# Will this change to a Trainium2 kernel pass its check?

The kernel runs 3 model parts in a row (falcon, hunyuan, whisper) on the 8 cores of one Trainium2 chip. It is written with Tile and Bass and kept as a source tree under src/, which a build step joins into one file. The check builds it, runs it in the instruction-level simulator with the race detector on, and compares the outputs with a reference. The source before the change passes.

## The change

~~~diff
--- a/src/common/layout.py
+++ b/src/common/layout.py
@@ -32,7 +32,7 @@
     wmod01=R2, bm01r=R2 + 11264, wqkv=R2 + 16896, bqkvr=R2 + 28512, cond=R2 + 29568, hrows=R2 + 29920,
     bqkv=R2 - 1056, sq=R2 - 1568, ss=R2 - 1184, hT=R2, zn=R2 + 30048, wmod2=R3, z=R3 + 5632,
     w_o=R1, w_cq=R0, w_co=R2, qT=R4, kT=R4 + 3072, V=R4 + 6144, pt=R4 + 8288, mix=R4 + 22112,
-    memx=R3 + 9856, wckv=R5 + 8192,
+    memx=R0 + 8128, wckv=R5 + 8192,
     wmod345=R0, p=R4, cpt=R4 + 4096, mix2=R4 + 7168, mix2T=R4 + 9984, q2=R4 + 12096, x2b=R4 + 13632, csq=R4 + 15744,
     qc=R5, cT=R5 + 3072, x2rows=R5 + 5184, rall=R5 + 8000, x2tok=R5 + 11072, cAll=R3,
     w_up=R1, part=R1 + 16896, w_down=R0, gate=R0 + 16896, hid=R0 + 22528,
@@ -44,7 +44,6 @@
     condT=(5,), modps=(6, 7, 3), b01ps=(5,), bqkvps=(6,), turnh=(4,), turnv=(6,),
     tp=(4, 5, 6, 7),
     se=(0, 1, 2, 0, 1, 5), s=(0, 1), st=(2, 4), row=(7,), pv=(6,),
-    ttp=(0, 1), kv=(4, 5), tkn=(6,),
     xot=(1, 2), mxt=(3,), acc=(0, 1, 2),
     cacc=(0, 1), cs=(3, 4, 7, 3, 0, 1, 4, 7), css=(2,), ctp=(5,), cpv=(6,), m2t=(2,), coacc=(0, 1, 7),
     mean=(3,), var=(4,), gps=(5, 6, 5), bps=(7,), xps=(6, 7),
@@ -81,7 +80,7 @@
     _apart("hunyuan's first weights beside falcon's down phase", down + FALCON_KEPT + first)
     x = [(FALCON["outbuf"], FALCON["outbuf"] + 24 * KB)]
     x.append((FALCON["outbuf"] + 24 * KB, FALCON["outbuf"] + 32 * KB))
-    norm = _of(HUNYUAN, hT=16896, zn=4096, z=4224, wmod2=5632, w_o=30976, memx=4096, wckv=5632, qT=8288)
+    norm = _of(HUNYUAN, hT=16896, zn=4096, z=4224, wmod2=5632, w_o=30976, wckv=5632, qT=8288)
     first = [span for span in first if span[1] <= R2 + 29920]
     first = [span for span in first if span[0] >= R2 + 16896 or span[1] <= R2]
     _apart("hunyuan's x beside its first stages", x + norm + first + EARLY + HUNYUAN_KEPT)
--- a/src/falcon/down.py
+++ b/src/falcon/down.py
@@ -48,7 +48,7 @@
     def plan(rank):
         return [Move.of(ALL_ENGINES if i == 1 else NEAR_ENGINES, part[:], [(rank ^ i, k.recv[s][:, i - 1, :])])]
     lag = 3.0 if s < NS - 1 else 16.0
-    c = k.send(name + ".send", lambda: k.exchange.deliver(plan, "all", [k.recv[s][:, i - 1, :]]), [b], 8, lag)
+    k.sent[s, i] = c = k.send(name + ".send", lambda: k.exchange.deliver(plan, "all", [k.recv[s][:, i - 1, :]]), [b], 8, lag)
     add = lambda: nc.vector.tensor_tensor(rest[:], rest[:], k.recv[s][:, i - 1, :], ALU.add)
     return op(name + ".add", {"dve": (dve_us(DC), add)}, [c, *waits], 50 + s)
 def plan_down(k, s):
@@ -57,7 +57,7 @@
     add = lambda: nc.vector.tensor_tensor(rest[:], k.x2[s][:], k.b_down[:], ALU.add)
     k.down_base[s] = got = k.ops(tag)(f"{tag}.base", {"dve": (0.6, add)}, [k.hid_ready[s][0]], 50 + s)
     for i, bank in ((1, "acc"), (2, "s0"), (3, "acc")):
-        k.down_added[s] = got = _plan_for_peer(k, s, i, bank, rest, [got])
+        got = _plan_for_peer(k, s, i, bank, rest, [got])
     return _plan_own(k, s, "s1", rest, [got])
 def make_outbuf(k):
     k.outbuf = [Rows(k.at("outbuf", [P, 8, DC], BF, f"outbuf{s}", plus=8 * s * KB)) for s in range(NS)]
--- a/src/falcon/plan.py
+++ b/src/falcon/plan.py
@@ -51,7 +51,7 @@
     tiles = receive()
     k.exchange.open(Block([*k.recv, *k.outbuf, *tiles], 3 * NS + NS + 1 + len(tiles)))
     loaded = k.load("guest", *plan_first(), [k.up_read[3][3]], prio=70)
-    k.here, k.stored, k.down_base, k.down_pe, k.down_added = {}, {}, {}, {}, {}
+    k.here, k.stored, k.down_base, k.down_pe, k.sent = {}, {}, {}, {}, {}
     for s in range(NS):
         plan_gather(k, s, plan_down(k, s))
         if s < NS - 1:
--- a/src/hunyuan/ahead.py
+++ b/src/hunyuan/ahead.py
@@ -3,9 +3,11 @@
 from src.hunyuan.attention import alloc_attention, max_of, scores_of
 from src.hunyuan.config import D, E, KT, NT, SL
 from src.common.weights import rows_along, rows_apart
-from src.hunyuan.cross import plan_text
+from src.hunyuan.cross import (
+    alloc_text, plan_text, text_bias, text_gain, text_gained, text_kv, text_turn, text_turned,
+)
 from src.hunyuan.mod import matvec_steps, mod_finish, plan_wmod, silu_steps
-from src.hunyuan.oproj import square
+from src.hunyuan.oproj import load_own_rows, square
 from src.hunyuan.qkv import (
     alloc_heads, alloc_norm, alloc_stats, ln_apply, qk_out, qk_turn, qkv_bias, qkv_matmul, rms_apply, rms_scale,
     stats_steps, turn_steps,
@@ -53,8 +55,31 @@
             done = op(f"{tag}.{n}.out", {engine: (us_out, out)}, [first], 4, closes=[first], scope="h_" + tag)
             turned[t0 // 2].append(done)
     projected = plan_qkv(k, f, op, turned, bias)
-    return plan_loads(k, f, turned[NT // 2 - 1], projected)
-def plan_loads(k, f, turned, projected):
+    settled = f.settle("settle_parts", "all", f.sent[3, 3], 8.0, 8.5)
+    last, text = plan_loads(k, f, turned[NT // 2 - 1], projected, settled)
+    plan_text_kv(k, op, text, settled)
+    return last
+def plan_text_kv(k, op, loaded, settled):
+    at = lambda name, engine, us, emit, deps, prio, **kw: op(
+        f"h_text.{name}", {engine: (us, emit)}, deps, prio, scope="h_text", **kw)
+    memory = at("alloc", "dve", 0.1, lambda: alloc_text(k), [settled], 4)
+    turned, normed = [], []
+    for g in range(2):
+        tp = Later(lambda: k.bank("tp", [128, 4, 256], BF, name="ttp"))
+        a = at(f"turn{g}", "pe", 0.55, lambda g=g, tp=tp: text_turn(k, g, tp.open()), [loaded, memory], 59, opens="tp")
+        turned.append(at(f"turned{g}", "dve", 0.65, lambda g=g, tp=tp: text_turned(k, g, tp), [a], 5, closes=[a]))
+    for i in range(2):
+        kv, cell = Later(lambda: k.bank("tp", [128, 2, SL], F32, name="kv")), {}
+        def scale(i=i, cell=cell):
+            cell["ss"] = rms_scale(k, k.kz[i][:])
+        a = at(f"kv{i}", "pe", 1.45, lambda i=i, kv=kv: text_kv(k, i, kv.open()), turned, 59, opens="tp")
+        b = at(f"bias{i}", "dve", 0.6, lambda i=i, kv=kv: text_bias(k, i, kv), [a], 5, closes=[a])
+        c = at(f"rms{i}", "act", 0.9, scale, [b], 5)
+        normed.append(at(f"norm{i}", "dve", 0.3, lambda i=i, cell=cell: rms_apply(k, k.kz[i][:], cell["ss"], k.kn[i][:]), [c], 5))
+    tq = Later(lambda: k.bank("tp", [128, 2, 2, 128], BF, name="tkn"))
+    a = at("gain", "pe", 0.3, lambda: text_gain(k, tq.open()), normed, 59, opens="tp")
+    at("gained", "act", 0.75, lambda: text_gained(k, tq), [a], 5, closes=[a])
+def plan_loads(k, f, turned, projected, settled):
     def w_o():
         k.wo = square(k, "w_o", lambda src: rows_along(src, KT))
         k.stream.section("w_o", [k.wo.loads()])
@@ -69,13 +94,14 @@
         k.stream.section("w_co", [k.wco.loads()])
     def text():
         k.stream.section("text", [plan_text(k)])
-    last = f.stored[2][1]
+    last, ops = f.stored[2][1], {}
     for name, size, emit, free in (
-        ("small", 0.6, small, [f.down_pe[3, 2]]), ("w_o", 4.0, w_o, []), ("text", 1.2, text, [f.down_added[3]]),
+        ("small", 0.6, small, [f.down_pe[3, 2]]), ("text", 1.2, text, []), ("w_o", 4.0, w_o, []),
+        ("own_rows", 0.3, lambda: load_own_rows(k, k.nc.sync), [settled]),
         ("w_cq", 4.0, w_cq, [*turned, f.down_pe[3, 0]]), ("w_co", 4.0, w_co, [projected]),
     ):
-        last = f.load("h_" + name, size, emit, [last, *free], prio=61)
-    return last
+        last = ops[name] = f.load("h_" + name, size, emit, [last, *free], prio=61)
+    return last, ops["text"]
 def plan_qkv(k, f, op, turned, bias):
     def alloc():
         alloc_norm(k)
--- a/src/hunyuan/cross.py
+++ b/src/hunyuan/cross.py
@@ -7,7 +7,7 @@
 from src.common.tensor import accumulate, chain, turn
 from src.common.weights import rows_along
 from src.hunyuan.config import D, D_TXT, E, H, HALF, KT, M_TXT, OWN, SL
-from src.hunyuan.qkv import by_head, rms_apply, rms_scale
+from src.hunyuan.qkv import by_head
 def plan_text(k):
     k.memx = k.at("memx", [128, 2, D_TXT], BF)
     k.wckv = k.at("wckv", [128, 2, 8, SL], BF)
@@ -15,35 +15,28 @@
         Load(k.memx, [(k.memx[:], k.ins["mem"].rearrange("(t p) n -> p t n", p=128))]),
         Load(k.wckv, [(k.wckv[:, i, :, :], rows_along(k.ins[n], 8)) for i, n in enumerate(("w_ck", "w_cv"))]),
     ]
+def text_turn(k, g, tp):
+    mem = lambda kk: [k.memx[:, i, 4 * g + kk::8] for i in range(2)]
+    turn_chunks(k.nc, tp, range(4), mem, k.ident)
+def text_turned(k, g, tp):
+    copy(k.nc, DVE, k.memT[:, 4 * g:4 * g + 4, :], tp[:])
+def text_kv(k, i, kv):
+    chain(k.nc, kv[:], [(k.memT[:, kt, block(i)], k.wckv[:, :, kt, :]) for kt in range(8)])
+def text_bias(k, i, kv):
+    nc = k.nc
+    nc.vector.tensor_tensor(k.kz[i][:], by_head(kv[:, 0, :]), by_head(k.bckv[:, 0:SL]), ALU.add)
+    nc.vector.tensor_tensor(k.vc[:, i, :, 0:E], by_head(kv[:, 1, :]), by_head(k.bckv[:, SL:2 * SL]), ALU.add)
+def text_gain(k, tq):
+    turn(k.nc, [(tq[0:E, h, i, :], k.kn[i][:, h, :]) for i in range(2) for h in range(2)], k.ident)
+def text_gained(k, tq):
+    scale(k.nc, ACT, k.kc[0:E, :, :].rearrange("p h (i k) -> p h i k", i=2), tq[0:E, :, :, :], k.gk[0:E, 1:2])
+def alloc_text(k):
+    k.memT = k.keep("memT", [128, 8, M_TXT], BF, "early")
+    k.kz, k.kn = ([k.keep(f"{name}{i}", [128, 2, E], dtype, "early") for i in range(2)] for name, dtype in (("kz", F32), ("kn", BF)))
+    k.kc = k.keep("kc", [128, 2, M_TXT], BF, "early")
+    k.vc = k.keep("vc", [128, 2, 2, E + 1], BF, "early")
+    k.nc.vector.memset(k.vc[:, :, :, E:E + 1], 1.0)
 @scoped
-def text_turn(k):
-    nc = k.nc
-    k.memT = k.keep("memT", [128, 8, M_TXT], BF, "early")
-    for g in range(2):
-        tp = k.bank("ttp", [128, 4, 256], BF)
-        mem = lambda kk: [k.memx[:, i, 4 * g + kk::8] for i in range(2)]
-        turn_chunks(nc, tp, range(4), mem, k.ident)
-        copy(nc, DVE, k.memT[:, 4 * g:4 * g + 4, :], tp[:])
-@scoped
-def text_kv(k, i):
-    nc = k.nc
-    kv = k.bank("kv", [128, 2, SL], F32)
-    chain(nc, kv[:], [(k.memT[:, kt, block(i)], k.wckv[:, :, kt, :]) for kt in range(8)])
-    z = k.z.next()
-    kv = kv[:].rearrange("p a (h e) -> p (a h) e", e=E)
-    nc.vector.tensor_tensor(z[:], kv, by_head(k.bckv[:]), ALU.add)
-    nc.gpsimd.tensor_copy(k.vc[:, i, :, 0:E], z[:, 2:4, :])
-    k.kz[i] = z
-@scoped
-def text_norm(k, i):
-    k.kn[i], z = k.keep(f"kn{i}", [128, 2, E], BF, "early"), k.kz[i][:, 0:2, :]
-    rms_apply(k, z, rms_scale(k, z), k.kn[i][:])
-@scoped
-def text_gain(k):
-    nc = k.nc
-    tq = k.bank("tkn", [128, 2, 2, 128], BF)
-    turn(nc, [(tq[0:E, h, i, :], k.kn[i][:, h, :]) for i in range(2) for h in range(2)], k.ident)
-    scale(nc, ACT, k.kc[0:E, :, :].rearrange("p h (i k) -> p h i k", i=2), tq[0:E, :, :, :], k.gk[0:E, 1:2])
 def text_share(k):
     k.exchange.broadcast(k.Kall[0:E], k.kc[0:E], repeat="R p h k -> S p R h k")
     k.exchange.broadcast(k.Vall[:], k.vc[:], repeat="R p t h e -> S p R t h e")
--- a/src/hunyuan/plan.py
+++ b/src/hunyuan/plan.py
@@ -7,13 +7,12 @@
 from src.hunyuan.config import D, E, H, HALF, HID, HT, KT, M_TXT, NT, OWN, SL
 from src.hunyuan.context import warm_pe
 from src.hunyuan.cross import (
-    alloc_cross, co_part, cq_group, cq_norm, cross_scores, cross_turn, cross_values, text_gain, text_kv,
-    text_norm, text_share, text_turn, turn_mix2,
+    alloc_cross, co_part, cq_group, cq_norm, cross_scores, cross_turn, cross_values, text_share, turn_mix2,
 )
 from src.hunyuan.ffn import alloc_ffn, prepare_up, up_first, up_second
 from src.hunyuan.mod import mod_finish, mod_matvec, plan_wmod
 from src.hunyuan.norm2 import centre, deviation, gate_rows, own_gate, residual_rows, split_gate
-from src.hunyuan.oproj import load_own_rows, o_group, residual_base, square, turn_mix
+from src.hunyuan.oproj import o_group, residual_base, turn_mix
 from src.hunyuan.qkv import plan_wqkv
 from src.hunyuan.vectors import plan_early_vectors, turn_vectors
 def plan_first(k):
@@ -31,17 +30,13 @@
     k.mixg = [k.keep(f"mixg{hf}", [HALF, 8, SL], BF, "early") for hf in range(2)]
     k.m2, k.m345 = (k.keep(f"mall{n}", [128, 8, n]) for n in (11, 33))
     k.exchange.open(Block([k.m2, k.Kall, k.Vall, *k.mixg], 5))
-    k.kn, k.kz = {}, {}
-    load_own_rows(k, nc.sync)
     k.cols = [block(j) for j in range(33)]
     part2 = k.keep("part2", [128, 11])
-    k.kc = k.keep("kc", [128, 2, M_TXT], BF, "early")
-    k.vc = k.keep("vc", [128, 2, 2, E + 1], BF, "early")
-    nc.vector.memset(k.vc[:, :, :, E:E + 1], 1.0)
     def second():
         mod_matvec(k, k.wm2, k.cols[0:KT], part2[:])
         k.exchange.broadcast(k.m2[:], part2[:], repeat="R p t -> S p R t")
-    self_attention(k, second, lambda: text_turn(k))
+        text_share(k)
+    self_attention(k, second, lambda: turn_vectors(k))
 def to_x1(k):
     nc = k.nc
     nc.scalar.preload_act_table_set("natural_log_exp_and_others")
@@ -50,18 +45,11 @@
     k.x1b = k.keep("x1b", [128, KT, OWN], BF, "early")
     k.mixT = k.keep("mixT", [128, KT, OWN], BF, "early")
     k.u = k.ring("u", [128, 4, OWN], F32, 2, "early")
-    text_kv(k, 0)
-    text_norm(k, 0)
-    text_kv(k, 1)
-    text_norm(k, 1)
-    turn_vectors(k)
     mod_finish(k, k.m2[:], k.modT[:, 0:KT], k.vecT[:, 0:KT])
     residual_base(k)
     turn_mix(k, 0)
     warm_pe(k, 3, 7)
     turn_mix(k, 1)
-    text_gain(k)
-    text_share(k)
     for g in range(0, KT, 4):
         o_group(k, g)
 def to_x2(k):
~~~

## Review

The diff moves the text key and value work of hunyuan into the overlap with falcon and moves memx from R3 + 9856 to R0 + 8128. This read of src/common/layout.py asks at which offsets memx, wckv and their neighbours lie and how the banks are assigned.

~~~text
$ cat -n src/common/layout.py | sed -n '1,80p'
1	KB = 1024
2	END = 207 * KB + 512
3	SHARED = (209920, END)
4	FALCON = dict(
5	    w_up0=0, w_up1=16 * KB,
6	    x_late=0,
7	    h_in=16 * KB,
8	    w_o=32 * KB,
9	    mix_in=48 * KB,
10	    outbuf=32 * KB,
11	    own=76 * KB,
12	    h2=64 * KB,
13	    x2=80 * KB,
14	    mix_src=88 * KB,
15	    x=92 * KB, xn=100 * KB, h=108 * KB, w_qkv=124 * KB, v=148 * KB, ka=153 * KB, qa=161 * KB, pt=169 * KB,
16	    mix=181 * KB, junk=182 * KB,
17	    w_up2=92 * KB, w_up3=108 * KB, w_down1=124 * KB, w_down2=140 * KB, recv=156 * KB, part=168 * KB,
18	    rest=181 * KB,
19	)
20	FALCON_KEPT = [(189 * KB, SHARED[0])]
21	FALCON_BANKS = dict(acc=(0, 1), s0=(2,), s1=(3,), st=(4,), pv=(6, 7))
22	R4 = 0
23	R0 = R4 + 24640
24	R5 = R0 + 32768
25	E1 = R5 + 13824
26	R2 = E1 + 21440
27	R1 = R2 + 34144
28	R3 = R1 + 30976
29	E2 = R3 + 16896
30	E3 = E2 + 23904
31	HUNYUAN = dict(
32	    wmod01=R2, bm01r=R2 + 11264, wqkv=R2 + 16896, bqkvr=R2 + 28512, cond=R2 + 29568, hrows=R2 + 29920,
33	    bqkv=R2 - 1056, sq=R2 - 1568, ss=R2 - 1184, hT=R2, zn=R2 + 30048, wmod2=R3, z=R3 + 5632,
34	    w_o=R1, w_cq=R0, w_co=R2, qT=R4, kT=R4 + 3072, V=R4 + 6144, pt=R4 + 8288, mix=R4 + 22112,
35	    memx=R3 + 9856, wckv=R5 + 8192,
36	    wmod345=R0, p=R4, cpt=R4 + 4096, mix2=R4 + 7168, mix2T=R4 + 9984, q2=R4 + 12096, x2b=R4 + 13632, csq=R4 + 15744,
37	    qc=R5, cT=R5 + 3072, x2rows=R5 + 5184, rall=R5 + 8000, x2tok=R5 + 11072, cAll=R3,
38	    w_up=R1, part=R1 + 16896, w_down=R0, gate=R0 + 16896, hid=R0 + 22528,
39	    t4=R4, o=R4 + 5632, xb=R4 + 7168, u3=R4 + 17856, recv=R2, outg=R2 + 16896,
40	)
41	EARLY = [(E1, R2 - 1568), (E2, E3)]
42	HUNYUAN_KEPT = [(E3, SHARED[0])]
43	HUNYUAN_BANKS = dict(
44	    condT=(5,), modps=(6, 7, 3), b01ps=(5,), bqkvps=(6,), turnh=(4,), turnv=(6,),
45	    tp=(4, 5, 6, 7),
46	    se=(0, 1, 2, 0, 1, 5), s=(0, 1), st=(2, 4), row=(7,), pv=(6,),
47	    ttp=(0, 1), kv=(4, 5), tkn=(6,),
48	    xot=(1, 2), mxt=(3,), acc=(0, 1, 2),
49	    cacc=(0, 1), cs=(3, 4, 7, 3, 0, 1, 4, 7), css=(2,), ctp=(5,), cpv=(6,), m2t=(2,), coacc=(0, 1, 7),
50	    mean=(3,), var=(4,), gps=(5, 6, 5), bps=(7,), xps=(6, 7),
51	    up=(0, 1, 2, 3, 4, 5), dn=(0, 1, 2, 3, 4, 0, 1, 2, 3, 4, 0, 1, 2, 3, 4, 0, 1, 0),
52	)
53	WHISPER = dict(memT=R1, w_up=R0, w_down=R2, w_coO=R0 + 22528, w_coC=R0 + 25088)
54	WHISPER_EARLY = [(E1, R2), (E2, E3), (R4 + 9280, R4 + 17856)]
55	WHISPER_BESIDE = [(R3, E2), (R1 + 15360, R1 + 16896), (R5, R5 + 11072), (R4 + 17856, R0), (R0 + 31744, R5),
56	                  (R1 + 25344, R3), (R0 + 16896, R0 + 22528)]
57	WHISPER_BEHIND = [(R1 + 16896, R1 + 25344), (R0 + 26368, R0 + 31744), (R0 + 12800, R0 + 16896), (R4, R4 + 9280),
58	                  (R2 + 12800, R2 + 16896), (R2 + 19712, R1)]
59	WHISPER_KEPT = WHISPER_BESIDE + WHISPER_BEHIND
60	WHISPER_BANKS = dict(
61	    lnA=(5,), hT=(7, 5), b_qkv=(2,), xres=(3,), qk=(6,), v=(7,),
62	    qkT=(5,), qkcT=(7,), s=(6, 5, 7), sPT=(6,), smix=(5,),
63	    memT=(0, 1), kv=(2, 3, 4), kv_late=(6, 7),
64	    x=(5, 6), gram=(7,),
65	    cqrows=(0,), cqgb=(5,), cq=(7,), cqT=(7,), cqcT=(5,),
66	    cs=(0, 3), PT=(0, 3, 1, 4), norm=(0,), co=(2,), coc=(5,),
67	    upgb=(4,), x2t=(7,), up=(0, 1, 2, 3, 4), dn=(7, 5, 0), ln3=(6,), red=(4,),
68	)
69	def _apart(what, spans):
70	    spans = sorted(spans)
71	    for (_, end), (start, _) in zip(spans, spans[1:]):
72	        assert end <= start, (what, end, start)
73	def _of(places, **sizes):
74	    return [(places[key], places[key] + size) for key, size in sizes.items()]
75	def check():
76	    for kept in (FALCON_KEPT, HUNYUAN_KEPT + EARLY, WHISPER_KEPT + WHISPER_EARLY):
77	        _apart("spans of a layer", kept + [SHARED])
78	    down = _of(FALCON, w_up0=32 * KB, outbuf=32 * KB, h2=12 * KB, own=3 * KB, x2=8 * KB, w_down1=32 * KB,
79	               recv=24 * KB, rest=8 * KB)
80	    first = _of(HUNYUAN, wmod01=11264, bm01r=5632, wqkv=11616, bqkvr=1056, cond=352, hrows=192, bqkv=1056, sq=384, ss=128)
~~~

The layout gives R0 = 24640, so memx moves to 24640 + 8128 = 32768, which is the start of falcon's outbuf at 32 KB and lies inside w_cq at R0. This read of src/hunyuan/ahead.py asks which operations run ahead, under which dependencies, and how the loads of small, w_o, text, w_cq and w_co are chained before the change.

~~~text
$ cat -n src/hunyuan/ahead.py | sed -n '1,80p'
1	from src.common.base import BF, F32
2	from src.common.planner import SEM_US, Later
3	from src.hunyuan.attention import alloc_attention, max_of, scores_of
4	from src.hunyuan.config import D, E, KT, NT, SL
5	from src.common.weights import rows_along, rows_apart
6	from src.hunyuan.cross import plan_text
7	from src.hunyuan.mod import matvec_steps, mod_finish, plan_wmod, silu_steps
8	from src.hunyuan.oproj import square
9	from src.hunyuan.qkv import (
10	    alloc_heads, alloc_norm, alloc_stats, ln_apply, qk_out, qk_turn, qkv_bias, qkv_matmul, rms_apply, rms_scale,
11	    stats_steps, turn_steps,
12	)
13	from src.hunyuan.vectors import bias_steps, early_vector_steps, head_vector_steps, plan_late_vectors
14	def receive(k):
15	    k.start()
16	    k.m01 = k.keep("mall22", [128, 8, 22])
17	    return [k.m01]
18	def plan_ahead(k, f, loaded):
19	    op, send = f.plan.op, f.plan.send
20	    f.plan.add_banks("tp", len(k.memory.banks["tp"]))
21	    alloc_stats(k)
22	    def run(name, steps, deps, prio):
23	        for n, (engine, us, emit) in enumerate(steps):
24	            deps = [op(f"{name}.{n}", {engine: (us, emit)}, deps, prio, scope="h_" + name)]
25	        return deps[0]
26	    def at_once(name, steps, deps, prio):
27	        emit = lambda: [emit() for _, _, emit in steps]
28	        first = op(name, {steps[0][0]: (steps[0][1], emit)}, deps, prio, scope="h_" + name)
29	        return op(name + ".rest", {name: (sum(us + SEM_US for _, us, _ in steps[1:]), lambda: None)}, [first])
30	    part01, k.mod01 = k.keep("part01", [128, 22]), k.keep("mod01", [128, 22])
31	    silu = at_once("silu", silu_steps(k), [loaded], 50.3)
32	    matvec = matvec_steps(k, k.wm01, [slice(t, D, KT) for t in range(KT)], part01[:])
33	    share = at_once("matvec", matvec, [silu], 50.3)
34	    gather = lambda: k.exchange.broadcast(k.m01[:], part01[:], "all", repeat="R p t -> S p R t")
35	    sent = send("send_mod", gather, [share], 6, 5.0)
36	    vectors = at_once("vectors", early_vector_steps(k), [share], 50.4)
37	    heads = at_once("heads", head_vector_steps(k), [vectors], 50.4)
38	    bias = at_once("bias", bias_steps(k), [heads], 50.4)
39	    finish = lambda: mod_finish(k, k.m01[:], k.mod01[:], k.b01[:])
40	    mod = run("mod", [("dve", 0.7, finish)], [sent, vectors], 50.5)
41	    applied = []
42	    for tt in range(NT):
43	        stats = run(f"stats{tt}", stats_steps(k, tt), [f.here[tt // 2]], 51.0 + tt // 2)
44	        apply = lambda tt=tt: ln_apply(k, tt)
45	        applied.append(run(f"apply{tt}", [("dve", 0.6, apply)], [stats, *f.stored[tt // 2]], 51.1 + tt // 2))
46	    turned = {}
47	    for t0 in range(0, NT, 2):
48	        steps, deps, tag = turn_steps(k, t0, t0 + 1), [mod, *applied[t0:t0 + 2]], f"turn{t0}"
49	        turned[t0 // 2] = []
50	        for n in range(0, len(steps), 2):
51	            (pe, us, emit), (engine, us_out, out) = steps[n:n + 2]
52	            first = op(f"{tag}.{n}", {pe: (us, emit)}, deps, 52.5 + 0.1 * t0, opens="tp", scope="h_" + tag)
53	            done = op(f"{tag}.{n}.out", {engine: (us_out, out)}, [first], 4, closes=[first], scope="h_" + tag)
54	            turned[t0 // 2].append(done)
55	    projected = plan_qkv(k, f, op, turned, bias)
56	    return plan_loads(k, f, turned[NT // 2 - 1], projected)
57	def plan_loads(k, f, turned, projected):
58	    def w_o():
59	        k.wo = square(k, "w_o", lambda src: rows_along(src, KT))
60	        k.stream.section("w_o", [k.wo.loads()])
61	    def w_cq():
62	        k.wcq = square(k, "w_cq", rows_apart)
63	        k.stream.section("w_cq", [k.wcq.loads()])
64	    def small():
65	        k.wm2, plan_m2 = plan_wmod(k, "wmod2", 22 * 128, 11 * 128)
66	        k.stream.section("first", [plan_m2, plan_late_vectors(k)])
67	    def w_co():
68	        k.wco = square(k, "w_co", rows_apart)
69	        k.stream.section("w_co", [k.wco.loads()])
70	    def text():
71	        k.stream.section("text", [plan_text(k)])
72	    last = f.stored[2][1]
73	    for name, size, emit, free in (
74	        ("small", 0.6, small, [f.down_pe[3, 2]]), ("w_o", 4.0, w_o, []), ("text", 1.2, text, [f.down_added[3]]),
75	        ("w_cq", 4.0, w_cq, [*turned, f.down_pe[3, 0]]), ("w_co", 4.0, w_co, [projected]),
76	    ):
77	        last = f.load("h_" + name, size, emit, [last, *free], prio=61)
78	    return last
79	def plan_qkv(k, f, op, turned, bias):
80	    def alloc():
~~~

Lines 57 to 78 of ahead.py chain w_cq only on turned, f.down_pe[3, 0] and the load before it, so no line there orders w_cq after the turns of memx. The diff also moves text_share and turn_vectors into self_attention's callbacks. This read of src/hunyuan/attention.py asks what alloc_attention, self_attention and its two callbacks do with banks and order.

~~~text
$ cat -n src/hunyuan/attention.py | sed -n '1,76p'
1	from src.common.base import ALU, BF, F32, block
2	from src.common.evacuate import ACT, copy
3	from src.common.ordering import scoped
4	from src.common.planner import in_order
5	from src.common.softmax import divide_by_sums, exp_shifted, row_max
6	from src.common.tensor import chain, to_row
7	from src.hunyuan.config import E, NT, SL, T
8	def alloc_attention(k):
9	    k.sps = k.ring("s", [128, 512], F32)
10	    k.stps = k.ring("st", [128, 2, 512], F32)
11	    k.pt = k.ring("pt", [128, NT, 384], BF, 3)
12	    k.mix = k.ring("mix", [128, 3, SL], BF, 2)
13	    k.neg = k.ring("neg", [128, 3, 2], F32, 4)
14	    k.negb = k.ring("negb", [128, 3], BF, 4)
15	    k.rec = k.ring("rec", [128, 3], F32, 2)
16	    k.units = [{"id": (hf, h), "neg": k.neg.next()} for hf in range(2) for h in range(2)]
17	    for hf in range(2):
18	        k.units[2 * hf]["mix"] = k.units[2 * hf + 1]["mix"] = k.mix.next()
19	def scores_of(k, u, i, keys, s):
20	    (hf, h), n = u["id"], keys.stop - keys.start
21	    chain(k.nc, s[:, 0:n], [(k.qT[:, h, block(3 * hf + i)], k.kT[:, h, keys.start:keys.stop])])
22	def max_of(k, u, i, part, keys, s):
23	    row_max(k.nc, u["neg"][:, i, part:part + 1], s[:, 0:keys.stop - keys.start], negate=True)
24	def score_max(k, u, i, part, keys, s=None):
25	    s = s or k.sps.next()
26	    scores_of(k, u, i, keys, s)
27	    max_of(k, u, i, part, keys, s)
28	def max_row(k, u):
29	    nc, (hf, h) = k.nc, u["id"]
30	    row = k.bank("row", [128, 384], F32)
31	    neg = k.negb.next()
32	    nc.vector.tensor_tensor(neg[:], u["neg"][:, :, 0], u["neg"][:, :, 1], ALU.min)
33	    for i in range(3):
34	        to_row(nc, row[96:97, block(i)], neg[:, i:i + 1], k.ident)
35	    copy(nc, ACT, k.qT[96:97, h, block(3 * hf, 3)], row[96:97, :])
36	def exp_scores(k, u, pair):
37	    nc, (hf, h) = k.nc, u["id"]
38	    if pair == 0:
39	        u["pt"] = k.pt.next()
40	    st = k.stps.next()
41	    for j in range(2):
42	        chain(nc, st[:, j, 0:384], [(k.kT[:, h, block(2 * pair + j)], k.qT[:, h, block(3 * hf, 3)])])
43	    exp_shifted(nc, u["pt"][:, 2 * pair:2 * pair + 2, :], st[:, :, 0:384])
44	def weigh_values(k, u, i):
45	    nc, (_, h) = k.nc, u["id"]
46	    if i == 0:
47	        u["pv"] = k.bank("pv", [128, 3, E + 1], F32)
48	    chain(nc, u["pv"][:, i, :], [(u["pt"][:, t, block(i)], k.V[:, t, h, :]) for t in range(NT)])
49	    if i == 2:
50	        divide_by_sums(nc, u["mix"][:, :, E * h:E * h + E], u["pv"], k.rec.next()[:])
51	def maxima(k, n, part, *tiles):
52	    cut = 512 if n < 2 else 384
53	    for i in tiles:
54	        score_max(k, k.units[n], i, part, range(cut, T) if part else range(0, cut))
55	@scoped
56	def self_attention(k, second, last):
57	    def E_(n, pair):
58	        exp_scores(k, k.units[n], pair)
59	    def V(n, i):
60	        weigh_values(k, k.units[n], i)
61	    def M(n, part, i):
62	        maxima(k, n, part, i)
63	    def R(n):
64	        max_row(k, k.units[n])
65	    def X(hf):
66	        k.exchange.broadcast(k.mixg[hf][:], k.units[2 * hf]["mix"][:], alone=hf == 1,
67	                             rearrange="R (S j) t f -> S (t j) R f", sizes={"j": 16, "t": 3})
68	    for n in range(2):
69	        for i in range(3):
70	            score_max(k, k.units[n], i, 1, range(512, T), k.bank("se", [128, 512], F32))
71	        if n == 0:
72	            second()
73	            R(0)
74	    jobs = dict(E=E_, R=R, M=M, V=V, X=X, L=last)
75	    in_order("E00 R1 M200 E01 M210 M201 E02 M211 M202 E10 M212 V00 R2 M300 E11 V01 M310 M301 E12 M311 V02", jobs)
76	    in_order("M302 E20 M312 V10 R3 E21 V11 E22 V12 X0 E30 V20 E31 V21 E32 L V22 V30 V31 V32 X1", jobs)
~~~

memx, outbuf and w_cq now share bytes from 32768. This search asks which lines of the docs treat a tile placed at an offset over an older tile.

~~~text
$ grep -rnE 'overlap|released|use after|stale|evict' docs
(library or docs, not printed)
~~~

Line 76 of attention.py calls L between V21 and V22, while the pv tile of that unit in bank 6 is open, and turnv is also bank 6. This read of src/hunyuan/vectors.py asks which bank turn_vectors takes and where bckv and gk come from.

~~~text
$ cat -n src/hunyuan/vectors.py | sed -n '1,72p'
1	from src.common.base import ALU, BF, F32
2	from src.common.ordering import scoped
3	from src.common.stream import Load, rows_of
4	from src.common.tensor import spread_row, to_column, turn
5	from src.common.vectors import Stack, on_all_partitions, side_by_side
6	from src.hunyuan.config import D, E, KT, SCALE, SL
7	def plan_early_vectors(k):
8	    ins = k.ins
9	    k.cond = k.at("cond", [1, SL], BF)
10	    k.bm01r = k.at("bm01r", [1, 2 * D], BF)
11	    k.bqkvr = k.at("bqkvr", [1, 3 * SL], BF)
12	    k.hrows = k.at("hrows", [20, E], BF)
13	    heads = [(k.hrows[i:i + 1, :], rows_of(ins[n])) for i, n in enumerate(("g_qn", "g_kn", "g_cqn", "g_ckn"))]
14	    heads.append((k.hrows[4:20, :], ins["b_cq"].rearrange("(h e) -> h e", e=E)))
15	    return [
16	        Load(k.cond, [(k.cond[:], ins["cond"][:, :])]),
17	        Load(k.bm01r, [(k.bm01r[:], rows_of(ins["b_mod"][0:2 * D]))]),
18	        side_by_side(k, k.bqkvr, ("b_q", "b_k", "b_v"), SL),
19	        Load(k.hrows, heads),
20	    ]
21	def early_vector_steps(k):
22	    nc, ps = k.nc, []
23	    k.b01 = k.keep("b01", [128, 22])
24	    def columns():
25	        ps.append(k.bank("b01ps", [128, 22], F32))
26	        for i in range(2):
27	            for t in range(KT):
28	                j = KT * i + t
29	                to_column(nc, ps[0][:, j:j + 1], k.bm01r[:, D * i + t:D * (i + 1):KT], k.ones)
30	    def out():
31	        nc.vector.tensor_copy(k.b01[:, 0:KT], ps[0][:, 0:KT])
32	        nc.vector.tensor_scalar(k.b01[:, KT:22], ps[0][:, KT:22], 1.0, None, ALU.add)
33	    return [("pe", 1.4, columns), ("dve", 0.2, out)]
34	def bias_steps(k):
35	    nc, ps = k.nc, []
36	    k.bqkv = k.at("bqkv", [128, 3 * SL], BF)
37	    parts = ((0, 0, 2 * SL), (1, 2 * SL, 3 * SL))
38	    def spread():
39	        ps.append(k.bank("bqkvps", [128, 2, 512], F32))
40	        for i, c0, c1 in parts:
41	            spread_row(nc, ps[0][:, i, 0:c1 - c0], k.ones, k.bqkvr[:, c0:c1])
42	    def out():
43	        for i, c0, c1 in parts:
44	            nc.vector.tensor_copy(k.bqkv[:, c0:c1], ps[0][:, i, 0:c1 - c0])
45	    return [("pe", 0.4, spread), ("dve", 0.8, out)]
46	def plan_late_vectors(k):
47	    k.late = Stack(k, "late_rows", [("b_mod", 2 * D), "b_o", "b_co", "b_down", "b_up"])
48	    k.vcol = k.late.at
49	    k.bckv = k.keep("bckv", [128, 2 * SL], BF)
50	    return [k.late.load(), on_all_partitions(k, k.bckv, ("b_ck", "b_cv"), SL)]
51	def head_vector_steps(k):
52	    nc, ps = k.nc, []
53	    k.headT = k.keep("headT", [E, 20])
54	    k.gk = k.keep("gk", [128, 2])
55	    def turn_rows():
56	        ps.append(k.bank("turnh", [128, 32], BF))
57	        turn(nc, [(ps[0][0:E, 0:20], k.hrows[:])], k.ident)
58	    def out():
59	        nc.vector.memset(k.gk[:], 1.0)
60	        nc.vector.tensor_copy(k.headT[:], ps[0][0:E, 0:20])
61	        for i in range(2):
62	            gq, gk = (k.headT[:, j:j + 1] for j in (2 * i, 2 * i + 1))
63	            nc.vector.scalar_tensor_tensor(k.gk[0:E, i:i + 1], gq, SCALE, gk, ALU.mult, ALU.mult)
64	    return [("pe", 0.2, turn_rows), ("dve", 0.4, out)]
65	@scoped
66	def turn_vectors(k):
67	    nc = k.nc
68	    ps = k.bank("turnv", [128, 96], BF)
69	    k.late.turn(k, ps)
70	    k.vecT = k.keep("vecT", [128, 83])
71	    nc.vector.tensor_copy(k.vecT[:], ps[:, 0:83])
72	    nc.vector.tensor_scalar(k.vecT[:, 22:33], k.vecT[:, 22:33], 1.0, None, ALU.add)
~~~

vectors.py line 68 takes bank turnv, which layout.py line 44 sets to 6, the bank of pv in line 46. The docs search pointed to docs/trainium-docs/programming-models/02-tile.md, lines 36 to 71, where tiles placed by offset may share bytes and first writes wait for older users; this read asks what Tile does when an older tile is used after a newer one.

~~~text
$ cat -n docs/trainium-docs/programming-models/02-tile.md | sed -n '44,72p'
(library or docs, not printed)
~~~

Lines 48 to 64 of that page say a tile's first write waits for the last use of older tiles on its bytes. The bank of turnv can coincide with the open pv tile, so the scheduler's freedom to reorder matters. This search asks where src sets a schedule mode, a priority or an order for the Tile context.

~~~text
$ grep -rnE 'schedule|TileContext|tile_critical|priority|add_dep|wait_for|def scoped|def under' src
src/main.py:5:from src.schedule import run
src/common/evacuate.py:37:        with self.tc.tile_critical(name=name, done=done):
src/common/stream.py:2:from src.common.ordering import hold, wait_for
src/common/stream.py:23:        with nc.named_scope("load_" + name), self.tc.tile_critical(name="load_" + name, done=done):
src/common/stream.py:41:                wait_for(self.tc, first, inst, "keep bulk loads out of the exchange's way")
src/common/context.py:16:        stack.enter_context(tc.manual_schedule())
src/common/planner.py:1:from src.common.ordering import under, wait_for
src/common/planner.py:104:                wait_for(self.tc, o.last, o.pace.last, "pacing")
src/common/ordering.py:2:def wait_for(tc, inst, after, reason):
src/common/ordering.py:9:def under(nc, tag, emit):
src/common/ordering.py:14:def scoped(stage):
~~~

Only src/common/context.py line 16 enters the manual schedule in src, and it does so without engines. turnv and pv share bank 6 while pv is open. This search asks whether the docs say that each engine then keeps program order.

~~~text
$ grep -rnE manual_schedule docs/trainium-docs/programming-models
(library or docs, not printed)
~~~

The docs search pointed to 02-tile.md line 184, which says that inside a manual_schedule region entered without engines every engine issues in written order. This read of src/common/vectors.py asks which engine late.turn uses for the turnv tile and what stack it reads.

~~~text
$ cat -n src/common/vectors.py | sed -n '1,26p'
1	from src.common.base import BF, P
2	from src.common.stream import Load, rows_of
3	from src.common.tensor import turn
4	class Stack:
5	    def __init__(self, k, title, vectors):
6	        self.at, self.parts, self.height = {}, [], 0
7	        cuts = [v if isinstance(v, tuple) else (v, 0) for v in vectors]
8	        counts = [(k.ins[name].shape[0] - lo) // P for name, lo in cuts]
9	        self.tile = k.keep(title, [sum(counts), P], BF)
10	        for (name, lo), n in zip(cuts, counts):
11	            rows = slice(self.height, self.height + n)
12	            self.parts.append((self.tile[rows, :], k.ins[name][lo : lo + P * n].rearrange("(n p) -> n p", p=P)))
13	            self.at[name] = self.height
14	            self.height += n
15	    def load(self):
16	        return Load(self.tile, self.parts)
17	    def turn(self, k, ps):
18	        return turn(k.nc, [(ps[:, 0 : self.height], self.tile[:])], k.ident)
19	def rows_load(k, tile, names):
20	    return Load(tile, [(tile[n : n + 1], rows_of(k.ins[name][:])) for n, name in enumerate(names)])
21	def side_by_side(k, tile, names, width):
22	    return Load(tile, [(tile[:, i * width : (i + 1) * width], rows_of(k.ins[n])) for i, n in enumerate(names)])
23	def on_all_partitions(k, tile, names, width):
24	    rows = tile.shape[0]
25	    src = [rows_of(k.ins[n]).to_broadcast([rows, width]) for n in names]
26	    return Load(tile, [(tile[:, i * width : (i + 1) * width], ap) for i, ap in enumerate(src)])
~~~

Stack.turn writes turnv through turn, so it stands on the PE between V21 and V22. This read of src/common/softmax.py asks which engine reads pv for the division, and which part of it.

~~~text
$ cat -n src/common/softmax.py | sed -n '1,13p'
1	from src.common.base import ACTF, ALU, AXX
2	from src.common.evacuate import spread
3	def row_max(nc, out, scores, negate=False):
4	    return nc.vector.tensor_reduce(out=out, in_=scores, axis=AXX, op=ALU.max, **(dict(negate=True) if negate else {}))
5	def exp_rows(nc, out, scores, bias, scale, total=None):
6	    more = {} if total is None else dict(accum_out=total)
7	    return nc.scalar.activation(out=out, in_=scores, func=ACTF.Exp, bias=bias, scale=scale, **more)
8	def exp_shifted(nc, out, scores, scale=1.0):
9	    return nc.scalar.activation(out, scores, ACTF.Exp, scale=scale)
10	def divide_by_sums(nc, out, pv, rec):
11	    width = out.shape[2]
12	    nc.vector.reciprocal(rec, pv[:, :, width])
13	    return nc.vector.tensor_tensor(out=out, in0=pv[:, :, 0:width], in1=spread(rec, width), op=ALU.mult)
~~~

softmax.py lines 12 and 13 read every row of pv on nc.vector after V22. This read asks what the manual schedule does where a written order contradicts the waits.

~~~text
$ cat -n docs/trainium-docs/programming-models/02-tile.md | sed -n '182,206p'
(library or docs, not printed)
~~~

Line 206 asks, for such a region, for a written order that can run: if the slot for which one instruction waits is freed by nothing but a later one of its own engine, the build ends in a deadlock error. This read of src/hunyuan/context.py asks whether k.bank there uses HUNYUAN_BANKS, in which turnv and pv are both bank 6.

~~~text
$ cat -n src/hunyuan/context.py | sed -n '1,14p'
1	from src.common.arena import Memory
2	from src.common.context import Context
3	from src.common.layout import EARLY, HUNYUAN, HUNYUAN_BANKS, HUNYUAN_KEPT
4	from src.hunyuan.config import EPS
5	class Hunyuan(Context):
6	    def __init__(self, program):
7	        memory = Memory(program.arena, HUNYUAN, HUNYUAN_KEPT, HUNYUAN_BANKS, early=EARLY)
8	        super().__init__(program, "hunyuan", 1, memory)
9	    def start(self):
10	        self.ones = self.consts.ones(self.nc.vector)
11	        self.eps = self.consts.eps(EPS, self.nc.vector)
12	        self.modT = self.keep("modT", [128, 66])
13	def warm_pe(k, n, b):
14	    k.warm(n, b, k.ones)
~~~

src/hunyuan/context.py line 7 answers that k.bank uses HUNYUAN_BANKS, so turnv and pv are both bank 6. The order of the w_cq load against the memx turns, and of the text load against the turns of outbuf, stayed open. Does the build report a deadlock in self_attention?

## Verdict

1. The change moves the text work ahead, shifts memx to 24640 + 8128 = 32768, and passes turn_vectors instead of text_turn as the callback last of self_attention.
2. Bank 6 weighs most: attention.py line 76 runs V20, E31, V21, E32, L, V22. V20 takes pv, V22 writes its third row, and softmax.py lines 12 and 13 then read the rows of pv. L now takes turnv (vectors.py line 68). layout.py lines 44 and 46 put both in bank 6; context.py of hunyuan, line 7, uses that map. Before, L took ttp in banks 0 and 1, and turn_vectors ran in to_x1, after self_attention.
3. src/common/context.py line 16 enters manual_schedule without engines, so the PE keeps the written order (02-tile.md line 184). The turn into turnv must wait for the last use of pv, the division, which needs V22, a later PE instruction. 02-tile.md line 206 asks for a written order that can run; this one closes a circle through the division. The deadlock should fire.
4. memx under w_cq: ahead.py line 75 gives w_cq no dependency on the memx turns; own_rows after settle likely delays it. Open.
5. memx over outbuf0: the text load has no dependency on turned[0]; likely late enough. Open, but weaker than step 3.

Forecast: deadlock.

## The check

~~~text
tile_stack_falcon_hunyuan_whisper.py: 51 modules, 3514 lines
E   concourse.bass_interp.DeadlockException: Deadlock detected!
E   Tile turnv_531_11925 (needed by I-11926, InstMatmult from src/common/tensor.py:12) is waiting for a slot of tag 'offset=12288 bytes=2048 bufs=1 align_bytes=32' of pool 'banks' (bufs=1); all of that tag's slots are held by pv_528_11903.
E   Tile wmod345_586_12439 (needed by I-12447, InstDMACopy from src/common/stream.py:31) is waiting for a slot of tag 'offset=24640 bytes=8448 bufs=1 align_bytes=32' of pool 'arena' (bufs=1); live tiles on the bytes of that tag's free slots: w_cq_451_11553, w_cq_452_11554.
E   If the tiles on a line above must be live at the same time, raise bufs= for their tag or give some of them another tag.
E   If tiles on the same bytes must be live at the same time, give one of them other bytes, for example with offset= or a larger ring window.
Core 0 deadlocked waiting for tile slot turnv_531_11925 (space=PSUM, bytes=262144, tag=Some("offset=12288 bytes=2048 bufs=1 align_bytes=32_banks_98")) in I-11926
Core 0 deadlocked waiting for tile slot wmod345_586_12439 (space=SB, bytes=1081344, tag=Some("offset=24640 bytes=8448 bufs=1 align_bytes=32_arena_95")) in I-12447
(cores stuck: [0]; every core's waits and its program are in check.log)
1 failed
~~~

## Finding the cause

The output names turnv in offset 12288, which is 6 banks of 2048, held by pv, as traced. With L where it stands, turnv needs a bank that is free between V21 and V22. This search asks which places in src/hunyuan name turnv, ttp or take the s banks.

~~~text
$ grep -rnE 'turnv|ttp|sps|"s"' src/hunyuan
src/hunyuan/cross.py:55:    k.csps = k.ring("cs", [OWN, 2, M_TXT], F32)
src/hunyuan/cross.py:89:        s = k.csps.next()
src/hunyuan/vectors.py:68:    ps = k.bank("turnv", [128, 96], BF)
src/hunyuan/attention.py:9:    k.sps = k.ring("s", [128, 512], F32)
src/hunyuan/attention.py:25:    s = s or k.sps.next()
src/hunyuan/ahead.py:68:        tp = Later(lambda: k.bank("tp", [128, 4, 256], BF, name="ttp"))
~~~

This search asks which lines of src/common/layout.py set turnv and the banks that pv, st, s and row hold in the changed kernel.

~~~text
$ grep -rnE 'turnv|pv=|ttp=|xot=' src/common/layout.py
21:FALCON_BANKS = dict(acc=(0, 1), s0=(2,), s1=(3,), st=(4,), pv=(6, 7))
44:    condT=(5,), modps=(6, 7, 3), b01ps=(5,), bqkvps=(6,), turnh=(4,), turnv=(6,),
46:    se=(0, 1, 2, 0, 1, 5), s=(0, 1), st=(2, 4), row=(7,), pv=(6,),
47:    xot=(1, 2), mxt=(3,), acc=(0, 1, 2),
48:    cacc=(0, 1), cs=(3, 4, 7, 3, 0, 1, 4, 7), css=(2,), ctp=(5,), cpv=(6,), m2t=(2,), coacc=(0, 1, 7),
~~~

The searches show that turnv is taken at vectors.py line 68 and set in layout.py line 44, and that s, drawn at attention.py line 25, holds banks 0 and 1. The last M of line 76 stands before L, so bank 0 is free there. Does turnv in bank 0 let the build and the run end?

The message names turnv_531, wanted by a matmul from src/common/tensor.py line 12, in the slot at offset 12288 of pool banks, which is bank 6 at 2048 bytes each, held by pv_528. The change passes turn_vectors as last to self_attention, so L, which attention.py line 76 runs between V21 and V22, now takes turnv. V20 took pv, V22 still writes it and divide_by_sums then reads it. layout.py lines 44 and 46 put turnv and pv in bank 6. The manual schedule keeps the written order on the PE, so the turn waits for a release that needs V22 behind it. wmod345 likely waits only as a consequence: the readers of w_cq on the PE stand behind that turn. Before the change L ran text_turn on ttp, in banks 0 and 1.

~~~diff
--- a/src/common/layout.py
+++ b/src/common/layout.py
@@ -41,7 +41,7 @@
 EARLY = [(E1, R2 - 1568), (E2, E3)]
 HUNYUAN_KEPT = [(E3, SHARED[0])]
 HUNYUAN_BANKS = dict(
-    condT=(5,), modps=(6, 7, 3), b01ps=(5,), bqkvps=(6,), turnh=(4,), turnv=(6,),
+    condT=(5,), modps=(6, 7, 3), b01ps=(5,), bqkvps=(6,), turnh=(4,), turnv=(0,),
     tp=(4, 5, 6, 7),
     se=(0, 1, 2, 0, 1, 5), s=(0, 1), st=(2, 4), row=(7,), pv=(6,),
     xot=(1, 2), mxt=(3,), acc=(0, 1, 2),
~~~

The build likely gets past turnv and wmod345, since bank 0 held the s tiles, whose last maxima are written before L. The run then likely passes; the remaining risk lies in the settle and the memx bytes, which were not closed.

~~~text
tile_stack_falcon_hunyuan_whisper.py: 51 modules, 3514 lines
Relative error of output 0 in the simulator: 4.741e-03
Relative error of output 1 in the simulator: 5.486e-03
Relative error of output 2 in the simulator: 7.070e-03
1 passed
~~~

## Why

The change passes turn_vectors to self_attention as its last callback, so step L in src/hunyuan/attention.py, line 76, writes turnv between V21 and V22. V20 has opened pv by then; V22 still writes its third row, and divide_by_sums reads pv after that. src/common/layout.py put turnv and pv in bank 6. In the written order on the PE the turn stood before V22, yet it waited for a slot whose release needed V22. The build stopped with a deadlock naming turnv, its slot held by pv, and also wmod345. Moving turnv to bank 0, the one edit, gave a passing run.

In these runs, a turn written between the matmuls that fill pv deadlocked with its tile in pv's bank, and held in another: ttp in banks 0 and 1 before the change, turnv in bank 0 after the patch.

Read before the verdict: src/common/layout.py:1-80, src/hunyuan/ahead.py:1-80, src/hunyuan/attention.py:1-76, src/hunyuan/vectors.py:1-72, docs/trainium-docs/programming-models/02-tile.md:44-72, src/common/vectors.py:1-26, src/common/softmax.py:1-13, docs/trainium-docs/programming-models/02-tile.md:182-206, src/hunyuan/context.py:1-14.
